# Will this change to a Trainium2 kernel pass its check?

The kernel runs 3 model parts in a row (granite350, mixerl, yuan) on the 8 cores of one Trainium2 chip. It is written with Tile and Bass and kept as a source tree under src/, which a build step joins into one file. The check builds it, runs it in the instruction-level simulator with the race detector on, and compares the outputs with a reference. The source before the change passes.

## The change

~~~diff
--- a/src/common/arena.py
+++ b/src/common/arena.py
@@ -2,7 +2,7 @@
 from src.common.isa import BANK, BF, F32, P
 CONSTS = {
     "ident": ((128,), BF), "mask": ((128,), BF), "mask_t": ((2, 128), BF), "ones": ((128,), F32), "neg": ((128,), F32),
-    "onesb": ((128,), BF), "negb": ((128,), BF), "half": ((8,), F32), "blank": ((512,), BF), "rows": ((128,), BF), "cols": ((60,), F32),
+    "onesb": ((128,), BF), "negb": ((128,), BF), "half": ((8,), F32), "blank": ((512,), BF), "rows": ((128,), BF), "cols": ((28,), F32),
 }
 GRANITE_W = {"g_wo": ((8, 128), BF), "g_wgu": ((8, 512), BF), "g_wd": ((2, 1024), BF)}
 MIXER_W = {"m_wtu": ((3, 512), BF), "m_wtd": ((4, 384), BF), "m_wup": ((8, 512), BF), "m_wdn": ((4, 1024), BF), "m_row": ((5, 128), BF), "m_vec": ((5, 128), BF)}
@@ -12,7 +12,7 @@
     "g_y": ((8, 128), BF), "m_y": ((3, 128), BF), "part": ((3, 1024), BF), "parts": ((3, 8, 128), BF),
 }
 GRANITE_FRONT = {
-    "g_x": ((8, 1024), BF), "g_wqkv": ((8, 256), BF), "g_cs": ((8, 2, 32), BF),     "g_rstd": ((8,), F32), "g_junk": ((1024,), BF), "g_xt": ((2, 8, 128), BF), "g_ss": ((8,), F32), "g_csr": ((2, 32), F32), "g_t1": ((3, 2, 32), F32), "g_t2": ((3, 2, 32), F32),
+    "g_x": ((8, 1024), BF), "g_wqkv": ((8, 256), BF), "g_gain": ((8,), BF), "g_ga": ((8,), F32), "g_cs": ((8, 2, 32), BF),     "g_rstd": ((8,), F32), "g_junk": ((1024,), BF), "g_xt": ((2, 8, 128), BF), "g_ss": ((8,), F32), "g_csr": ((2, 32), F32), "g_t1": ((3, 2, 32), F32), "g_t2": ((3, 2, 32), F32),
     "g_qk": ((2, 192), BF), "g_q": ((8, 2, 128), BF), "g_k": ((1024,), BF), "g_v": ((8, 66), BF), "g_nmx": ((2, 2), F32),
     "g_nm": ((2,), BF), "g_p": ((8, 2, 128), BF), "g_rs": ((2,), F32), "g_mixn": ((128,), BF),
 }
--- a/src/common/columns.py
+++ b/src/common/columns.py
@@ -1,15 +1,13 @@
 from src.common.isa import BF
-ROWS = {"g_a": 0, "g_m": 32, "b_tu": 33, "b_td": 37, "b_up": 40, "y_g": 44}
-GROUPS = [(0, 8), (32, 60)]
-COUNT = 60
-def turn(k, g, bank, at):
+ROWS = {"g_m": 0, "b_tu": 1, "b_td": 5, "b_up": 8, "y_g": 12}
+COUNT = 28
+def turn(k, bank, at):
     nc, m = k.nc, k.t
     pe, act, dve, pool = at
-    a, b = GROUPS[g]
-    turned = bank[:].bitcast(BF)[:, 0 : b - a]
-    nc.tensor.transpose(turned, m.rows[a:b, :], m.ident[a:b, a:b]).then_inc(k.pe, 1)
+    turned = bank[:].bitcast(BF)[:, 0:COUNT]
+    nc.tensor.transpose(turned, m.rows[0:COUNT, :], m.ident[0:COUNT, 0:COUNT]).then_inc(k.pe, 1)
     nc.vector.wait_ge(k.pe, pe + 1)
-    nc.vector.tensor_copy(m.cols[:, a:b], turned).then_inc(k.dve, 1)
+    nc.vector.tensor_copy(m.cols[:], turned).then_inc(k.dve, 1)
     return pe + 1, act, dve + 1, pool
 def col(k, name, i=0):
     return k.t.cols[:, ROWS[name] + i : ROWS[name] + i + 1]
--- a/src/common/consts.py
+++ b/src/common/consts.py
@@ -23,11 +23,8 @@
     nc.vector.wait_ge(k.dve, dve + 6)
     nc.vector.memset(t.g_k[64:65, :], 1.0).then_inc(k.dve, 1)
     nc.vector.memset(t.g_v[:, :, 64:65], 1.0).then_inc(k.dve, 1)
-    nc.gpsimd.memset(t.g_yall0[:], 0.0).then_inc(k.pool, 1)
-    nc.gpsimd.memset(t.m_yall[:], 0.0).then_inc(k.pool, 1)
-    nc.vector.memset(t.g_yall1[:], 0.0).then_inc(k.dve, 1)
     left["ident"], left["masks"], left["operands"] = (k.pool, pool + 2), (k.pool, pool + 5), (k.dve, dve + 9)
-    return pe, act, dve + 10, pool + 7
+    return pe, act, dve + 9, pool + 5
 def fill(k, n, at, left):
     nc = k.nc
     if at[0] == 0:
@@ -36,4 +33,7 @@
     for _ in range(n):
         nc.tensor.matmul(k.banks[FILLED][:], lhsT=k.t.blank[:, 0:128], rhs=k.t.blank[:], start=True, stop=True)
     return at
+def clear(k, i, at, left):
+    k.nc.vector.memset((k.t.g_yall0, k.t.g_yall1, k.t.m_yall)[i][:], 0.0).then_inc(k.dve, 1)
+    return at[0], at[1], at[2] + 1, at[3]
 
--- a/src/common/home.py
+++ b/src/common/home.py
@@ -3,7 +3,7 @@
 ARMS = 128
 ENGINES = (16, 16, 16, 16, 8, 8, 8, 8)
 TOTAL = sum(ENGINES)
-def send(k, sends, before):
+def send(k, sends):
     g = k.nc.gpsimd
     for arm in g.switch_core_id(n=ARMS):
         rank = arm.logical % CORES
@@ -12,5 +12,12 @@
         for ready, slots, block, landed in sends:
             g.wait_ge(*ready)
             g.remote_dma(slots[:, rank], block, landed, k.posted, home.peer_pid, home.peer_routing_id, home.peer_dma_mask)
-        g.wait_ge(k.posted, (before + len(sends)) * ENGINES[rank])
+def landed(k, waits, posts):
+    g = k.nc.gpsimd
+    for arm in g.switch_core_id(n=ARMS):
+        rank = arm.logical % CORES
+        for sem, count in waits if rank == 0 else ():
+            g.wait_ge(sem, count * TOTAL)
+        if posts:
+            g.wait_ge(k.posted, posts * ENGINES[rank])
 
--- a/src/common/kit.py
+++ b/src/common/kit.py
@@ -13,5 +13,7 @@
     k.y0_in, k.y2_in = ([nc.alloc_semaphore(f"{n}{i}") for i in range(2)] for n in ("y0_in", "y2_in"))
     k.y1_in, k.h2_in, k.yt_in = (nc.alloc_semaphore(n) for n in ("y1_in", "h2_in", "yt_in"))
     k.fold = nc.alloc_semaphore("fold")
+    k.shown = {n: tc.alloc_semaphore(f"shown {n}", fresh=True) for n in ("g_yall0", "g_yall1", "m_yall", "y_yall0", "y_yall1")}
+    k.end = tc.alloc_semaphore("end", fresh=True)
     return k
 
--- a/src/granite350/front.py
+++ b/src/granite350/front.py
@@ -9,7 +9,7 @@
     nc.tensor.wait_ge(*left["ident"])
     nc.tensor.wait_ge(k.load[f"x{t}"], 16)
     nc.tensor.wait_ge(*left["bank", bank])
-    group.turn(nc, b, [m.g_x[:, t, c * P : c * P + P] for c in range(8)], m.ident).then_inc(k.pe, 1)
+    group.turn(nc, b, [m.g_x[:, t, c::8] for c in range(8)], m.ident).then_inc(k.pe, 1)
     if t % 2 == 0:
         nc.vector.wait_ge(k.pe, pe + 1)
         nc.vector.tensor_copy(to, b).then_inc(k.dve, 1)
--- a/src/granite350/plan.py
+++ b/src/granite350/plan.py
@@ -16,11 +16,11 @@
         return [(f"x{t}", None, m.g_x[:, t], g["x"][t * P : t * P + P]) for t in tiles]
     def row(to, name):
         src = k.ins[name].rearrange("(c p) -> c p", p=P)
-        return "g_a" if to == "g_a" else "rows", None, m.rows[ROWS[to] : ROWS[to] + src.shape[0], :], src
+        return "rows", None, m.rows[ROWS[to] : ROWS[to] + src.shape[0], :], src
     yield from x(0)
-    yield row("g_a", "granite350_g_a")
+    yield "g_a", None, m.g_gain[:], g["g_a"].rearrange("(p c) -> p c", p=P)
     for n, a, b in (("w_q", 0, 128), ("w_k", 128, 192), ("w_v", 192, 256)):
-        yield "w_qkv", None, m.g_wqkv[:, :, a:b], rows(n)
+        yield "w_qkv", None, m.g_wqkv[:, :, a:b], g[n].rearrange("(p c) n -> p c n", p=P)
     for i, n in enumerate(("cos", "sin")):
         yield "cs", None, m.g_cs[:, :, i], rows(n)
     yield from x(1)
--- a/src/granite350/prepare.py
+++ b/src/granite350/prepare.py
@@ -3,21 +3,21 @@
 from src.common.isa import A
 def fold(k, at, left):
     nc, m = k.nc, k.t
-    nc.tensor.wait_ge(*left["ident"])
-    nc.tensor.wait_ge(k.load["g_a"], 16)
-    pe, act, dve, pool = columns.turn(k, 0, k.banks[PEAKS], at)
-    left["bank", PEAKS] = (k.dve, dve)
+    pe, act, dve, pool = at
+    nc.vector.wait_ge(k.load["g_a"], 16)
+    nc.vector.tensor_copy(m.g_ga[:], m.g_gain[:]).then_inc(k.dve, 1)
     nc.vector.wait_ge(k.load["w_qkv"], 48)
-    nc.vector.wait_ge(k.dve, dve)
+    nc.vector.wait_ge(k.dve, dve + 1)
     for c in range(8):
-        nc.vector.tensor_scalar(out=m.g_wqkv[:, c], in0=m.g_wqkv[:, c], scalar1=columns.col(k, "g_a", c), scalar2=None, op0=A.mult).then_inc(k.dve, 1)
-    left["w_qkv"] = (k.dve, dve + 8)
-    return pe, act, dve + 8, pool
+        nc.vector.tensor_scalar(out=m.g_wqkv[:, c], in0=m.g_wqkv[:, c], scalar1=m.g_ga[:, c : c + 1], scalar2=None, op0=A.mult).then_inc(k.dve, 1)
+    left["w_qkv"] = (k.dve, dve + 9)
+    return pe, act, dve + 9, pool
 def others(k, at, left):
     nc = k.nc
+    nc.tensor.wait_ge(*left["ident"])
     nc.tensor.wait_ge(k.load["rows"], 80)
     nc.tensor.wait_ge(*left["bank", PEAKS])
-    at = columns.turn(k, 1, k.banks[PEAKS], at)
+    at = columns.turn(k, k.banks[PEAKS], at)
     left["columns"] = left["bank", PEAKS] = (k.dve, at[2])
     return at
 
--- a/src/main.py
+++ b/src/main.py
@@ -1,5 +1,5 @@
-from src import schedule
-from src.common import arena, exchange, home, kit
+from src import outputs, schedule
+from src.common import arena, exchange, kit
 from src.granite350 import plan as granite_plan
 from src.mixerl import plan as mixer_plan
 from src.yuan import plan as yuan_plan
@@ -9,18 +9,14 @@
     nc = tc.nc
     with arena.slab_of(nc):
         k = kit.open_kit(tc, ins, [*granite_plan.SETS, *mixer_plan.SETS, *yuan_plan.SETS])
-        m = k.t
-        with tc.tile_critical(name="layers"):
+        tensors = {name: x[:] for name, x in vars(k.t).items()}
+        done = {(sem, 1): [tensors.pop(name)] for name, sem in k.shown.items()}
+        done[k.end, 5] = [*tensors.values(), *(b[:] for b in k.banks)]
+        with tc.tile_critical(name="layers", done=done):
             schedule.run(k)
-            for sem, count in ((k.y2_in[0], 2 * exchange.PIECE), (k.y2_in[1], 2 * exchange.PIECE), (k.sent, 39 * exchange.PIECE), (k.told, 22 * exchange.CREDIT)):
-                nc.gpsimd.wait_ge(sem, count)
-            for arm in nc.gpsimd.switch_core_id(n=home.ARMS):
-                if arm.logical % 8 == 0:
-                    for sem in (*k.y0_in, k.y1_in):
-                        nc.gpsimd.wait_ge(sem, home.TOTAL)
-        for (a, b), tiles in zip(granite_plan.OUT, (m.g_yall0, m.g_yall1)):
-            nc.sync.dma_start(out=outs[0].rearrange("(t p) (r d) -> p r t d", p=128, r=8)[:, :, a:b], in_=tiles[:].rearrange("p r (t d) -> p r t d", d=128))
-        nc.sync.dma_start(out=outs[1].rearrange("(t p) (r d) -> p r t d", p=128, r=8), in_=m.m_yall[:].rearrange("p r (t d) -> p r t d", d=128))
-        for i, tiles in enumerate((m.y_yall0, m.y_yall1)):
-            nc.sync.dma_start(out=outs[2][i * 128 : i * 128 + 128], in_=tiles[:].rearrange("p h r d -> p (h r d)"))
+            nc.gpsimd.wait_ge(k.sent, 39 * exchange.PIECE)
+            nc.gpsimd.wait_ge(k.told, 22 * exchange.CREDIT)
+            for engine in (nc.tensor, nc.scalar, nc.vector, nc.gpsimd, nc.sync):
+                engine.drain().then_inc(k.end, 1)
+        outputs.store(k, outs)
 
--- a/src/order.py
+++ b/src/order.py
@@ -1,25 +1,26 @@
 ORDER = [
-    ("consts",), ("squares", 0), ("fill", 7), ("turn", 0), ("scales", 0), ("squares", 1), ("prepare",), ("scales", 1), ("turn", 1), ("project", 0), ("project", 1),
-    ("others",), ("squares", 2), ("split", 0), ("split", 1), ("squares", 4), ("peak", 0, 0), ("turn", 2), ("turn", 3), ("scales", 2), ("row", 0),
-    ("project", 2), ("weights", 0), ("peak", 1, 0), ("squares", 3), ("scales", 3), ("row", 1), ("split", 2), ("norm", 0), ("scales", 4),
-    ("project", 3), ("turn", 4), ("mix", 0), ("weights", 1), ("peak", 2, 0), ("norm", 1), ("peak", 2, 1), ("squares", 6), ("squares", 5),
-    ("split", 3), ("send", 0), ("project", 4), ("row", 2), ("scales", 6), ("scales", 5), ("peak", 3, 0), ("mix", 1), ("weights", 2), ("peak", 3, 1),
-    ("split", 4), ("norm", 2), ("turn", 5), ("resid", 0), ("turn", 6), ("row", 3), ("mix", 2), ("send", 1), ("rturn", 0), ("project", 5),
-    ("peak", 4, 0), ("weights", 3), ("send", 2), ("squares", 7), ("split", 5), ("norm", 3), ("peak", 4, 1), ("resid", 1), ("peak", 4, 2),
-    ("rturn", 1), ("gate", 0), ("peak", 4, 3), ("turn", 7), ("project", 6), ("scales", 7), ("hturn", 0), ("mix", 3), ("send", 3), ("row", 4),
-    ("resid", 2), ("down", 0), ("peak", 5, 0), ("project", 7), ("split", 6), ("peak", 5, 1), ("rturn", 2), ("gate", 1), ("peak", 5, 2),
-    ("weights", 4), ("norm", 4), ("peak", 5, 3), ("hturn", 1), ("resid", 3), ("mix", 4), ("row", 5), ("gate", 2), ("send", 4), ("peak", 6, 0),
-    ("split", 7), ("down", 1), ("peak", 6, 1), ("hturn", 2), ("rturn", 3), ("peak", 6, 2), ("add", 0), ("fold", 0), ("down", 2), ("peak", 6, 3),
-    ("weights", 5), ("row", 6), ("resid", 4), ("peak", 7, 0), ("norm", 5), ("add", 1), ("peak", 7, 1), ("add", 2), ("peak", 7, 2), ("fold", 1),
-    ("mix", 5), ("peak", 7, 3), ("fold", 2), ("weights", 6), ("mstat", 0, 1), ("row", 7), ("mstat", 0, 0), ("send", 5), ("mstat", 0, 2), ("norm", 6),
-    ("resid", 5), ("rturn", 4), ("mix", 6), ("mvec",), ("weights", 7), ("mcenter", 0), ("mscale", 0), ("norm", 7), ("fold", 3), ("mup",), ("mix", 7),
-    ("gate", 3), ("mdn", 0), ("fold", 4), ("mdn", 1), ("mstat", 1, 0), ("send", 6), ("send", 7), ("hturn", 3), ("mdn", 2), ("mstat", 1, 1),
-    ("mstat", 1, 2), ("down", 3), ("gate", 4), ("rturn", 5), ("hturn", 4), ("mcenter", 1), ("mscale", 1), ("add", 3), ("mout",), ("fold", 5),
-    ("down", 4), ("resid", 6), ("gate", 5), ("fold", 6), ("resid", 7), ("fold", 7), ("rturn", 6), ("mcup", 0), ("mcup", 1), ("mcup", 3), ("hturn", 5),
-    ("mcup", 2), ("mcdn", 0), ("mbias",), ("add", 4), ("rturn", 7), ("mcdn", 1), ("gate", 6), ("mcdn", 2), ("madd", 0), ("down", 5), ("mhand", 0),
-    ("madd", 1), ("hturn", 6), ("mhand", 1), ("down", 6), ("gate", 7), ("hturn", 7), ("madd", 2), ("down", 7), ("add", 5), ("add", 6), ("add", 7),
-    ("yscale", 0), ("ygate", 0, 0), ("home", 0), ("yhid", 0, 0), ("yscale", 1), ("ygate", 0, 1), ("yhid", 0, 1), ("ygate", 1, 1), ("yturn", 0),
-    ("ygate", 1, 0), ("yhid", 1, 0), ("yhid", 1, 1), ("ydn", 0, 0), ("yturn", 1), ("ydn", 0, 1), ("ydn", 1, 0), ("yadd", 0, 0), ("home", 1),
-    ("ydn", 1, 1), ("yadd", 1, 0), ("yadd", 0, 1), ("yadd", 1, 1),
+  ("consts",), ("squares", 0), ("fill", 7), ("turn", 0), ("scales", 0), ("squares", 1), ("prepare",), ("scales", 1), ("turn", 1), ("project", 0), ("project", 1),
+  ("others",), ("squares", 2), ("split", 0), ("split", 1), ("squares", 4), ("peak", 0, 0), ("turn", 2), ("turn", 3), ("scales", 2), ("row", 0),
+  ("project", 2), ("weights", 0), ("peak", 1, 0), ("squares", 3), ("scales", 3), ("row", 1), ("split", 2), ("norm", 0), ("scales", 4),
+  ("project", 3), ("turn", 4), ("mix", 0), ("weights", 1), ("peak", 2, 0), ("norm", 1), ("peak", 2, 1), ("squares", 6), ("squares", 5),
+  ("split", 3), ("send", 0), ("project", 4), ("row", 2), ("scales", 6), ("scales", 5), ("peak", 3, 0), ("mix", 1), ("weights", 2), ("peak", 3, 1),
+  ("split", 4), ("norm", 2), ("turn", 5), ("clear", 0), ("resid", 0), ("turn", 6), ("row", 3), ("mix", 2), ("send", 1), ("rturn", 0), ("project", 5),
+  ("peak", 4, 0), ("weights", 3), ("send", 2), ("squares", 7), ("split", 5), ("norm", 3), ("peak", 4, 1), ("clear", 1), ("resid", 1), ("peak", 4, 2),
+  ("rturn", 1), ("gate", 0), ("peak", 4, 3), ("turn", 7), ("project", 6), ("scales", 7), ("hturn", 0), ("mix", 3), ("send", 3), ("row", 4),
+  ("clear", 2), ("resid", 2), ("down", 0), ("peak", 5, 0), ("project", 7), ("split", 6), ("peak", 5, 1), ("rturn", 2), ("gate", 1), ("peak", 5, 2),
+  ("weights", 4), ("norm", 4), ("peak", 5, 3), ("hturn", 1), ("resid", 3), ("mix", 4), ("row", 5), ("gate", 2), ("send", 4), ("peak", 6, 0),
+  ("split", 7), ("down", 1), ("peak", 6, 1), ("hturn", 2), ("rturn", 3), ("peak", 6, 2), ("add", 0), ("fold", 0), ("down", 2), ("peak", 6, 3),
+  ("weights", 5), ("row", 6), ("resid", 4), ("peak", 7, 0), ("norm", 5), ("add", 1), ("peak", 7, 1), ("add", 2), ("peak", 7, 2), ("fold", 1),
+  ("mix", 5), ("peak", 7, 3), ("fold", 2), ("weights", 6), ("mstat", 0, 1), ("row", 7), ("mstat", 0, 0), ("send", 5), ("mstat", 0, 2), ("norm", 6),
+  ("resid", 5), ("rturn", 4), ("mix", 6), ("mvec",), ("weights", 7), ("home", 0), ("mcenter", 0), ("mscale", 0), ("norm", 7), ("fold", 3), ("mup",), ("mix", 7),
+  ("gate", 3), ("mdn", 0), ("fold", 4), ("mdn", 1), ("mstat", 1, 0), ("send", 6), ("send", 7), ("hturn", 3), ("mdn", 2), ("mstat", 1, 1),
+  ("mstat", 1, 2), ("down", 3), ("gate", 4), ("rturn", 5), ("hturn", 4), ("mcenter", 1), ("mscale", 1), ("add", 3), ("mout",), ("fold", 5),
+  ("down", 4), ("resid", 6), ("gate", 5), ("fold", 6), ("resid", 7), ("fold", 7), ("rturn", 6), ("mcup", 0), ("mcup", 1), ("mcup", 3), ("hturn", 5),
+  ("mcup", 2), ("mcdn", 0), ("mbias",), ("add", 4), ("rturn", 7), ("mcdn", 1), ("gate", 6), ("mcdn", 2), ("madd", 0), ("down", 5), ("mhand", 0),
+  ("madd", 1), ("hturn", 6), ("mhand", 1), ("down", 6), ("gate", 7), ("hturn", 7), ("madd", 2), ("down", 7), ("add", 5), ("add", 6), ("add", 7), ("home", 1), ("show", 0),
+  ("yscale", 0), ("ygate", 0, 0), ("yhid", 0, 0), ("yscale", 1), ("ygate", 0, 1), ("yhid", 0, 1), ("ygate", 1, 1), ("yturn", 0),
+  ("ygate", 1, 0), ("yhid", 1, 0), ("yhid", 1, 1), ("ydn", 0, 0), ("yturn", 1), ("ydn", 0, 1), ("ydn", 1, 0), ("yadd", 0, 0), 
+  ("ydn", 1, 1), ("show", 1), ("yadd", 1, 0), ("yadd", 0, 1), ("yadd", 1, 1),
+ ("show", 2),
 ]
 
--- a/src/outputs.py
+++ b/src/outputs.py
@@ -1,12 +1,33 @@
 from src.common import home
+from src.common.exchange import PIECE
 from src.granite350.plan import OUT
 def send(k, g, at, left):
     m, flat = k.t, lambda x: x.rearrange("p t n -> p (t n)")
     if g == 0:
-        home.send(k, [(left["y0", OUT[0][1] - 1], m.g_yall0, flat(m.g_y[:, OUT[0][0] : OUT[0][1]]), k.y0_in[0])], 0)
+        home.send(k, [(left["y0", OUT[0][1] - 1], m.g_yall0, flat(m.g_y[:, OUT[0][0] : OUT[0][1]]), k.y0_in[0])])
     else:
         a, b = OUT[1]
-        last = max(left["y0", t] for t in range(a, b)), max(left["y1", i] for i in range(3))
-        home.send(k, [(last[0], m.g_yall1, flat(m.g_y[:, a:b]), k.y0_in[1]), (last[1], m.m_yall, flat(m.m_y[:]), k.y1_in)], 1)
+        last = max((left["y0", t] for t in range(a, b)), key=lambda x: x[1]), max((left["y1", i] for i in range(3)), key=lambda x: x[1])
+        home.send(k, [(last[0], m.g_yall1, flat(m.g_y[:, a:b]), k.y0_in[1]), (last[1], m.m_yall, flat(m.m_y[:]), k.y1_in)])
     return at
+def show(k, g, at, left):
+    inc = k.nc.gpsimd.sem_inc
+    if g == 0:
+        home.landed(k, [(k.y0_in[0], 1)], 0)
+        inc(k.shown["g_yall0"], 1)
+    elif g == 1:
+        home.landed(k, [(k.y0_in[1], 1), (k.y1_in, 1)], 3)
+        inc(k.shown["g_yall1"], 1)
+        inc(k.shown["m_yall"], 1)
+    else:
+        for i in range(2):
+            k.nc.gpsimd.wait_ge(k.y2_in[i], 2 * PIECE)
+            inc(k.shown[f"y_yall{i}"], 1)
+    return at
+def store(k, outs):
+    m, by_core = k.t, lambda out: out.rearrange("(t p) (r d) -> p r t d", p=128, r=8)
+    for out, (a, b), slots in ((outs[0], OUT[0], m.g_yall0), (outs[0], OUT[1], m.g_yall1), (outs[1], (0, 3), m.m_yall)):
+        k.nc.sync.dma_start(out=by_core(out)[:, :, a:b], in_=slots[:].rearrange("p r (t d) -> p r t d", d=128))
+    for i, slots in enumerate((m.y_yall0, m.y_yall1)):
+        k.nc.sync.dma_start(out=outs[2][i * 128 : i * 128 + 128], in_=slots[:].rearrange("p h r d -> p (h r d)"))
 
--- a/src/schedule.py
+++ b/src/schedule.py
@@ -4,9 +4,9 @@
 from src.mixerl import channels, finish as mixer_finish, norm, plan as mixer_plan, prepare as mixer_prepare, tokens
 from src.yuan import down, fold, gate, plan as yuan_plan
 STEPS = {
-    "consts": consts.emit, "fill": consts.fill, "prepare": prepare.fold, "others": prepare.others, "squares": scales.squares, "scales": scales.scales, "turn": front.turn, "project": front.project, "split": front.split,
+    "consts": consts.emit, "fill": consts.fill, "clear": consts.clear, "prepare": prepare.fold, "others": prepare.others, "squares": scales.squares, "scales": scales.scales, "turn": front.turn, "project": front.project, "split": front.split,
     "peak": attend.peak, "row": attend.row, "weights": attend.weights, "norm": attend.norm, "mix": attend.mix, "send": output.send_mix,
-    "resid": output.residual, "rturn": output.turn, "gate": ffn.gate, "hturn": ffn.turn, "down": ffn.down, "add": granite_finish.add, "home": outputs.send,
+    "resid": output.residual, "rturn": output.turn, "gate": ffn.gate, "hturn": ffn.turn, "down": ffn.down, "add": granite_finish.add, "home": outputs.send, "show": outputs.show,
     "mvec": mixer_prepare.spread, "mstat": norm.stats, "mcenter": norm.center, "mscale": norm.scale, "mup": tokens.up, "mdn": tokens.down,
     "mout": channels.hand_out, "mbias": channels.add_bias, "mcup": channels.up, "mcdn": channels.down, "madd": mixer_finish.add,
     "mhand": mixer_finish.hand_over,
~~~

## Review

The change touches src/common/arena.py, the memory layout. This read asks where g_gain, g_ga, cols, g_yall0, g_yall1 and m_yall are placed and which tiles may share their bytes.

~~~text
$ cat -n src/common/arena.py | sed -n '1,65p'
1	from types import SimpleNamespace
2	from src.common.isa import BANK, BF, F32, P
3	CONSTS = {
4	    "ident": ((128,), BF), "mask": ((128,), BF), "mask_t": ((2, 128), BF), "ones": ((128,), F32), "neg": ((128,), F32),
5	    "onesb": ((128,), BF), "negb": ((128,), BF), "half": ((8,), F32), "blank": ((512,), BF), "rows": ((128,), BF), "cols": ((60,), F32),
6	}
7	GRANITE_W = {"g_wo": ((8, 128), BF), "g_wgu": ((8, 512), BF), "g_wd": ((2, 1024), BF)}
8	MIXER_W = {"m_wtu": ((3, 512), BF), "m_wtd": ((4, 384), BF), "m_wup": ((8, 512), BF), "m_wdn": ((4, 1024), BF), "m_row": ((5, 128), BF), "m_vec": ((5, 128), BF)}
9	YUAN_W = {"y_w": ((8, 1376), BF), "y_wd": ((6, 2048), BF), "y_stage": ((2, 1376), BF), "y_fold": ((2, 688), F32)}
10	KEPT = {
11	    "m_bs": ((2, 3, 6), F32), "m_bg": ((2, 8, 18), F32), "g_yall0": ((8, 384), BF), "g_yall1": ((8, 640), BF), "m_yall": ((8, 384), BF),
12	    "g_y": ((8, 128), BF), "m_y": ((3, 128), BF), "part": ((3, 1024), BF), "parts": ((3, 8, 128), BF),
13	}
14	GRANITE_FRONT = {
15	    "g_x": ((8, 1024), BF), "g_wqkv": ((8, 256), BF), "g_cs": ((8, 2, 32), BF),     "g_rstd": ((8,), F32), "g_junk": ((1024,), BF), "g_xt": ((2, 8, 128), BF), "g_ss": ((8,), F32), "g_csr": ((2, 32), F32), "g_t1": ((3, 2, 32), F32), "g_t2": ((3, 2, 32), F32),
16	    "g_qk": ((2, 192), BF), "g_q": ((8, 2, 128), BF), "g_k": ((1024,), BF), "g_v": ((8, 66), BF), "g_nmx": ((2, 2), F32),
17	    "g_nm": ((2,), BF), "g_p": ((8, 2, 128), BF), "g_rs": ((2,), F32), "g_mixn": ((128,), BF),
18	}
19	GRANITE_FFN = {
20	    "g_xs": ((8, 128), BF), "g_mix": ((8, 128), BF), "g_mixg": ((3, 8, 128), BF), "g_x1n": ((8, 128), F32), "g_x1b": ((2, 128), BF),
21	    "g_junk1": ((8, 128), BF), "g_x1": ((8, 65), F32), "g_x1g": ((3, 8, 65), F32), "g_hr": ((8,), F32), "g_cc": ((8,), F32),
22	    "g_th": ((256,), F32), "g_tmp": ((256,), F32), "g_hid": ((256,), BF), "g_hidt": ((2, 128), BF),
23	}
24	MIXER = {
25	    "m_mv": ((3, 2), F32), "m_rs": ((3,), F32), "m_h": ((3, 128), F32), "m_hb": ((3, 128), BF),
26	    "m_u": ((4, 128), BF), "m_x2": ((3, 128), F32), "m_h2t": ((384,), BF), "m_h2g": ((8, 384), BF), "m_hid": ((4, 384), BF),
27	    "m_junk": ((2, 128), BF), "y_t": ((130,), F32), "y_g": ((8, 130), F32),
28	}
29	YUAN = {
30	    "y_hr": ((2,), F32), "y_cc": ((2,), F32), "y_th": ((2, 688), F32), "y_tmp": ((2, 688), F32), "y_hid": ((2, 688), BF),
31	    "y_hidt": ((2, 6, 128), BF), "y_y": ((2, 2, 128), BF), "y_yall0": ((2, 8, 128), BF), "y_yall1": ((2, 8, 128), BF),
32	}
33	LAYOUT = [
34	    ("consts", CONSTS, None), ("granite_w", GRANITE_W, None), ("mixer_w", MIXER_W, None), ("yuan_w", YUAN_W, None), ("kept", KEPT, None),
35	    ("front", GRANITE_FRONT, None), ("ffn", GRANITE_FFN, None), ("mixer", MIXER, "front"), ("yuan", YUAN, "ffn"),
36	]
37	SIZE = {BF: 2, F32: 4}
38	FRONT, PEAKS, WEIGHTS, MIXED, GATE = (0, 1), 2, (3, 4), 5, (6, 7)
39	HIDDEN, MIXED_UP = (0, 1, 2, 3), (4, 5)
40	FILLED = 2
41	def bytes_of(shape, dtype):
42	    n = SIZE[dtype]
43	    for d in shape:
44	        n *= d
45	    return (n + 31) // 32 * 32
46	def offsets():
47	    base, end, out = {}, 0, {}
48	    for region, tensors, on in LAYOUT:
49	        at = base[region] = end if on is None else base[on]
50	        for name, (shape, dtype) in tensors.items():
51	            out[name] = at
52	            at += bytes_of(shape, dtype)
53	        end = max(end, at)
54	    return out, end
55	def slab_of(nc):
56	    return nc.sbuf_tensor("slab", [P, offsets()[1] // 4], F32)
57	def open_slab(nc):
58	    table, size = offsets()
59	    start = nc.sbuf_base - size
60	    assert start % 32 == 0
61	    return SimpleNamespace(
62	        **{name: nc.alloc_sbuf_tensor_at(name, [P, *shape], dtype, offset=start + table[name])
63	           for _, tensors, _ in LAYOUT for name, (shape, dtype) in tensors.items()})
64	def open_banks(nc):
65	    return [nc.alloc_psum_tensor(f"bank{i}", [P, BANK], F32) for i in range(8)]
~~~

Lines 10 to 36 place g_yall0, g_yall1 and m_yall in the kept region with no overlay, mixer tiles over the front region, and y_yall0 and y_yall1 over the ffn region. This read of front.py asks how g_x, g_xt and g_wqkv pair their channel chunks, as the change alters the transposed slices.

~~~text
$ cat -n src/granite350/front.py | sed -n '1,61p'
1	from src.common import pe as group
2	from src.common.arena import FRONT
3	from src.common.isa import A, BF, P
4	def turn(k, t, at, left):
5	    nc, m = k.nc, k.t
6	    pe, act, dve, pool = at
7	    bank = FRONT[t % 2]
8	    b, to = k.banks[bank][:].bitcast(BF), m.g_xt[:, t % 2].rearrange("p c n -> p (c n)")
9	    nc.tensor.wait_ge(*left["ident"])
10	    nc.tensor.wait_ge(k.load[f"x{t}"], 16)
11	    nc.tensor.wait_ge(*left["bank", bank])
12	    group.turn(nc, b, [m.g_x[:, t, c * P : c * P + P] for c in range(8)], m.ident).then_inc(k.pe, 1)
13	    if t % 2 == 0:
14	        nc.vector.wait_ge(k.pe, pe + 1)
15	        nc.vector.tensor_copy(to, b).then_inc(k.dve, 1)
16	        left["x turned", t] = left["bank", bank] = (k.dve, dve + 1)
17	        return pe + 1, act, dve + 1, pool
18	    nc.scalar.wait_ge(k.pe, pe + 1)
19	    nc.scalar.copy(to, b).then_inc(k.act, 1)
20	    left["x turned", t] = left["bank", bank] = (k.act, act + 1)
21	    return pe + 1, act + 1, dve, pool
22	def project(k, t, at, left):
23	    nc, m = k.nc, k.t
24	    pe, act, dve, pool = at
25	    bank = FRONT[t % 2]
26	    qkv = k.banks[bank][:, 0:256]
27	    rstd = m.g_rstd[:, t : t + 1]
28	    nc.tensor.wait_ge(*left["x turned", t])
29	    nc.tensor.wait_ge(*left["w_qkv"])
30	    group.product(nc, qkv, [(m.g_xt[:, t % 2, c], m.g_wqkv[:, c]) for c in range(8)]).then_inc(k.pe, 1)
31	    nc.vector.wait_ge(*left["rstd", t])
32	    if t == 0:
33	        nc.vector.wait_ge(k.load["cs"], 32)
34	    nc.vector.tensor_scalar(out=m.g_csr[:], in0=m.g_cs[:, t], scalar1=rstd, scalar2=None, op0=A.mult).then_inc(k.dve, 1)
35	    nc.vector.wait_ge(k.pe, pe + 1)
36	    nc.vector.tensor_scalar(out=m.g_v[:, t, 0:64], in0=qkv[:, 192:256], scalar1=rstd, scalar2=None, op0=A.mult).then_inc(k.dve, 1)
37	    z = qkv[:, 0:192].rearrange("p (h s n) -> p h s n", h=3, s=2)
38	    cos = m.g_csr[:, 0:1].unsqueeze(1).broadcast_to([P, 3, 2, 32])
39	    sin = m.g_csr[:, 1:2].broadcast_to([P, 3, 32])
40	    nc.vector.wait_ge(k.dve, dve + 1)
41	    nc.vector.tensor_tensor(out=m.g_t1[:], in0=z, in1=cos, op=A.mult).then_inc(k.dve, 1)
42	    nc.vector.tensor_tensor(out=m.g_t2[:, :, 0], in0=z[:, :, 1], in1=sin, op=A.mult).then_inc(k.dve, 1)
43	    nc.vector.tensor_tensor(out=m.g_t2[:, :, 1], in0=z[:, :, 0], in1=sin, op=A.mult).then_inc(k.dve, 1)
44	    qk = m.g_qk[:, t % 2].rearrange("p (h s n) -> p h s n", h=3, s=2)
45	    nc.vector.wait_ge(k.dve, dve + 4)
46	    nc.vector.tensor_tensor(out=qk[:, :, 0], in0=m.g_t1[:, :, 0], in1=m.g_t2[:, :, 0], op=A.subtract).then_inc(k.dve, 1)
47	    nc.vector.wait_ge(k.dve, dve + 5)
48	    nc.vector.tensor_tensor(out=qk[:, :, 1], in0=m.g_t1[:, :, 1], in1=m.g_t2[:, :, 1], op=A.add).then_inc(k.dve, 1)
49	    left["v", t], left["rotated", t] = (k.dve, dve + 2), (k.dve, dve + 7)
50	    return pe + 1, act, dve + 7, pool
51	def split(k, t, at, left):
52	    nc, m = k.nc, k.t
53	    pe, act, dve, pool = at
54	    bank = k.banks[FRONT[t % 2]][:].bitcast(BF)
55	    nc.tensor.wait_ge(*left["rotated", t])
56	    group.turn(nc, bank, [m.g_qk[:, t % 2, h * 64 : h * 64 + 64] for h in range(3)], m.ident).then_inc(k.pe, 1)
57	    nc.scalar.wait_ge(k.pe, pe + 1)
58	    nc.scalar.copy(m.g_q[0:64, t].rearrange("p h n -> p (h n)"), bank[0:64, 0:256]).then_inc(k.act, 1)
59	    nc.scalar.copy(m.g_k[0:64, t * P : t * P + P], bank[0:64, 256:384]).then_inc(k.act, 1)
60	    left["qk", t] = left["bank", FRONT[t % 2]] = (k.act, act + 2)
61	    return pe + 1, act + 2, dve, pool
~~~

This read of plan.py asks what rows does with the weight rows and which SETS counts the g_a and rows loads carry.

~~~text
$ cat -n src/granite350/plan.py | sed -n '1,38p'
1	import concourse.bass as bass
2	from src.common.columns import ROWS
3	from src.common.isa import P
4	ALL, QUADS = ("core_a", "core_b", "hbm"), ("core_a", "core_b")
5	SPEC = {
6	    "granite350_w_q": (None, ALL), "granite350_w_k": (None, QUADS), "granite350_w_v": (None, QUADS), "granite350_w_o": (None, ALL),
7	    "granite350_w_gate": (None, ALL), "granite350_w_up": (None, ALL), "granite350_w_down": (ALL, None), "granite350_g_m": (ALL,),
8	}
9	OUT = [(0, 3), (3, 8)]
10	SETS = {"w_qkv": 3, "g_a": 1, "cs": 2, "xs": 1, "rows": 5, "w_o": 1, "w_gu": 2, "w_d": 1, **{f"x{t}": 1 for t in range(8)}}
11	def loads(k):
12	    m = k.t
13	    g = {n[len("granite350_") :]: v for n, v in k.ins.items() if n.startswith("granite350_")}
14	    rows = lambda name: g[name].rearrange("(c p) n -> p c n", p=P)
15	    def x(*tiles):
16	        return [(f"x{t}", None, m.g_x[:, t], g["x"][t * P : t * P + P]) for t in tiles]
17	    def row(to, name):
18	        src = k.ins[name].rearrange("(c p) -> c p", p=P)
19	        return "g_a" if to == "g_a" else "rows", None, m.rows[ROWS[to] : ROWS[to] + src.shape[0], :], src
20	    yield from x(0)
21	    yield row("g_a", "granite350_g_a")
22	    for n, a, b in (("w_q", 0, 128), ("w_k", 128, 192), ("w_v", 192, 256)):
23	        yield "w_qkv", None, m.g_wqkv[:, :, a:b], rows(n)
24	    for i, n in enumerate(("cos", "sin")):
25	        yield "cs", None, m.g_cs[:, :, i], rows(n)
26	    yield from x(1)
27	    core = k.nc.sync.partition_id()
28	    yield "xs", None, m.g_xs[:], rows("x")[:, :, bass.ds(core * P, P)]
29	    yield from x(2)
30	    for to, n in (("g_m", "granite350_g_m"), ("b_tu", "mixerl_b_tu0"), ("b_td", "mixerl_b_td0"), ("b_up", "mixerl_b_c0up"), ("y_g", "yuan_g_m")):
31	        yield row(to, n)
32	    yield "w_o", None, m.g_wo[:], rows("w_o")
33	    yield from x(3, 4)
34	    for n, a in (("w_gate", 0), ("w_up", 256)):
35	        yield "w_gu", None, m.g_wgu[:, :, a : a + 256], rows(n)
36	    yield from x(5, 6)
37	    yield "w_d", None, m.g_wd[:], rows("w_down")
38	    yield from x(7)
~~~

g_x and g_wqkv now both pair channel 8p+c. The hazards are left y1 picked by count, done semantics, clears against arrivals, pool blocking, strided transposes, and repacked offsets. This search asks how tile_critical and done are defined.

~~~text
$ grep -rnE 'tile_critical|fresh|done\b.*(:|=)|def sem_inc|def drain|def alloc_semaphore' lib/concourse
(library or docs, not printed)
~~~

The order list, the sends and the local writes decide whether a shown increment comes too early. This search asks for each writer and reader of the cleared or shown tiles, of posted and of the arrival semaphores in src/.

~~~text
$ grep -rnE 'yall|y0_in|y1_in|y2_in|posted|g_y\b|m_y\b|"y1"|"y0"|g_xt|g_x\b|k\.sent|k\.told' src
src/main.py:15:            for sem, count in ((k.y2_in[0], 2 * exchange.PIECE), (k.y2_in[1], 2 * exchange.PIECE), (k.sent, 39 * exchange.PIECE), (k.told, 22 * exchange.CREDIT)):
src/main.py:19:                    for sem in (*k.y0_in, k.y1_in):
src/main.py:21:        for (a, b), tiles in zip(granite_plan.OUT, (m.g_yall0, m.g_yall1)):
src/main.py:23:        nc.sync.dma_start(out=outs[1].rearrange("(t p) (r d) -> p r t d", p=128, r=8), in_=m.m_yall[:].rearrange("p r (t d) -> p r t d", d=128))
src/main.py:24:        for i, tiles in enumerate((m.y_yall0, m.y_yall1)):
src/outputs.py:6:        home.send(k, [(left["y0", OUT[0][1] - 1], m.g_yall0, flat(m.g_y[:, OUT[0][0] : OUT[0][1]]), k.y0_in[0])], 0)
src/outputs.py:9:        last = max(left["y0", t] for t in range(a, b)), max(left["y1", i] for i in range(3))
src/outputs.py:10:        home.send(k, [(last[0], m.g_yall1, flat(m.g_y[:, a:b]), k.y0_in[1]), (last[1], m.m_yall, flat(m.m_y[:]), k.y1_in)], 1)
src/common/kit.py:8:    k.sent, k.told, k.posted = (nc.alloc_semaphore(n) for n in ("sent", "told", "posted"))
src/common/kit.py:13:    k.y0_in, k.y2_in = ([nc.alloc_semaphore(f"{n}{i}") for i in range(2)] for n in ("y0_in", "y2_in"))
src/common/kit.py:14:    k.y1_in, k.h2_in, k.yt_in = (nc.alloc_semaphore(n) for n in ("y1_in", "h2_in", "yt_in"))
src/common/arena.py:11:    "m_bs": ((2, 3, 6), F32), "m_bg": ((2, 8, 18), F32), "g_yall0": ((8, 384), BF), "g_yall1": ((8, 640), BF), "m_yall": ((8, 384), BF),
src/common/arena.py:12:    "g_y": ((8, 128), BF), "m_y": ((3, 128), BF), "part": ((3, 1024), BF), "parts": ((3, 8, 128), BF),
src/common/arena.py:15:    "g_x": ((8, 1024), BF), "g_wqkv": ((8, 256), BF), "g_cs": ((8, 2, 32), BF),     "g_rstd": ((8,), F32), "g_junk": ((1024,), BF), "g_xt": ((2, 8, 128), BF), "g_ss": ((8,), F32), "g_csr": ((2, 32), F32), "g_t1": ((3, 2, 32), F32), "g_t2": ((3, 2, 32), F32),
src/common/arena.py:31:    "y_hidt": ((2, 6, 128), BF), "y_y": ((2, 2, 128), BF), "y_yall0": ((2, 8, 128), BF), "y_yall1": ((2, 8, 128), BF),
src/common/home.py:14:            g.remote_dma(slots[:, rank], block, landed, k.posted, home.peer_pid, home.peer_routing_id, home.peer_dma_mask)
src/common/home.py:15:        g.wait_ge(k.posted, (before + len(sends)) * ENGINES[rank])
src/common/consts.py:26:    nc.gpsimd.memset(t.g_yall0[:], 0.0).then_inc(k.pool, 1)
src/common/consts.py:27:    nc.gpsimd.memset(t.m_yall[:], 0.0).then_inc(k.pool, 1)
src/common/consts.py:28:    nc.vector.memset(t.g_yall1[:], 0.0).then_inc(k.dve, 1)
src/common/exchange.py:3:    sent = k.nc.gpsimd.remote_dma_broadcast_einops(out, mine, remote_sem=landed, local_sem=k.sent, repeat=pattern, sizes=sizes or None)
src/common/exchange.py:6:    sent = k.nc.gpsimd.remote_dma_broadcast_einops(out, mine, remote_sem=landed, local_sem=k.sent, rearrange="R p (S f) -> S p R f")
src/common/exchange.py:9:    given = k.nc.gpsimd.remote_sem_update_broadcast(remote_sem=sem, local_sem=k.told)
src/granite350/front.py:8:    b, to = k.banks[bank][:].bitcast(BF), m.g_xt[:, t % 2].rearrange("p c n -> p (c n)")
src/granite350/front.py:12:    group.turn(nc, b, [m.g_x[:, t, c * P : c * P + P] for c in range(8)], m.ident).then_inc(k.pe, 1)
src/granite350/front.py:30:    group.product(nc, qkv, [(m.g_xt[:, t % 2, c], m.g_wqkv[:, c]) for c in range(8)]).then_inc(k.pe, 1)
src/granite350/plan.py:16:        return [(f"x{t}", None, m.g_x[:, t], g["x"][t * P : t * P + P]) for t in tiles]
src/granite350/finish.py:9:    nc.vector.scalar_tensor_tensor(out=m.g_y[:, t], in0=k.banks[GATE[0]][:, 0:P], scalar=RESIDUAL, in1=m.g_x1n[:, t], op0=A.mult, op1=A.add).then_inc(k.dve, 1)
src/granite350/finish.py:10:    left["y0", t] = left["bank", GATE[0]] = (k.dve, dve + 1)
src/granite350/scales.py:9:    nc.scalar.activation(out=m.g_junk[:], in_=m.g_x[:, t], func=F.Square, scale=2.0**-5, accum_out=m.g_ss[:, t : t + 1]).then_inc(k.act, 1)
src/mixerl/tokens.py:33:    nc.vector.scalar_tensor_tensor(out=m.m_x2[:, i], in0=b, scalar=columns.col(k, "b_td", i), in1=m.g_y[:, i], op0=A.add, op1=A.add).then_inc(k.dve, 1)
src/mixerl/norm.py:5:    return k.t.g_y if n == 0 else k.t.m_x2
src/mixerl/norm.py:9:    nc.vector.wait_ge(*left["y0" if n == 0 else "x2", i])
src/mixerl/finish.py:10:    nc.vector.tensor_tensor(out=m.m_y[:, i], in0=k.banks[bank][:, 0:P], in1=m.m_x2[:, i], op=A.add).then_inc(k.dve, 1)
src/mixerl/finish.py:11:    left["y1", i] = left["bank", bank] = (k.dve, dve + 1)
src/mixerl/finish.py:19:    nc.tensor.wait_ge(*left["y1", i])
src/mixerl/finish.py:21:    group.turn(nc, b, [m.m_y[:, i]], m.ident).then_inc(k.pe, 1)
src/mixerl/finish.py:22:    nc.scalar.wait_ge(*left["y1", i])
src/mixerl/finish.py:23:    nc.scalar.activation(out=m.m_junk[:, i], in_=m.m_y[:, i], func=F.Square, scale=2.0**-4, accum_out=m.y_t[:, P + i : P + i + 1]).then_inc(k.act, 1)
src/yuan/down.py:20:    nc.vector.tensor_tensor(out=m.y_y[:, i, h], in0=k.banks[bank][:, 0:P], in1=m.m_y[:, i], op=A.add).then_inc(k.dve, 1)
(41 lines in all)
~~~

The home step picks the y1 entry with the greatest count. This read asks which engine semaphore each left y1 entry carries.

~~~text
$ cat -n src/mixerl/finish.py | sed -n '1,31p'
1	from src.common import exchange, parts, pe as group
2	from src.common.arena import HIDDEN, MIXED_UP
3	from src.common.isa import A, BF, F, P
4	def add(k, i, at, left):
5	    nc, m = k.nc, k.t
6	    bank = MIXED_UP[i % 2]
7	    pe, act, dve, pool = parts.collect(k, parts.MIXER[i], at, bank, left)
8	    nc.vector.wait_ge(*left["x2 + b"])
9	    nc.vector.wait_ge(k.pe, pe)
10	    nc.vector.tensor_tensor(out=m.m_y[:, i], in0=k.banks[bank][:, 0:P], in1=m.m_x2[:, i], op=A.add).then_inc(k.dve, 1)
11	    left["y1", i] = left["bank", bank] = (k.dve, dve + 1)
12	    parts.release(k, parts.MIXER[i], left)
13	    return pe, act, dve + 1, pool
14	def hand_over(k, i, at, left):
15	    nc, m = k.nc, k.t
16	    pe, act, dve, pool = at
17	    bank = HIDDEN[i]
18	    b = k.banks[bank][:].bitcast(BF)[:, 0:P]
19	    nc.tensor.wait_ge(*left["y1", i])
20	    nc.tensor.wait_ge(*left["bank", bank])
21	    group.turn(nc, b, [m.m_y[:, i]], m.ident).then_inc(k.pe, 1)
22	    nc.scalar.wait_ge(*left["y1", i])
23	    nc.scalar.activation(out=m.m_junk[:, i], in_=m.m_y[:, i], func=F.Square, scale=2.0**-4, accum_out=m.y_t[:, P + i : P + i + 1]).then_inc(k.act, 1)
24	    nc.vector.wait_ge(k.pe, pe + 1)
25	    nc.vector.tensor_copy(m.y_t[:, i * 64 : i * 64 + 64].bitcast(BF), b).then_inc(k.dve, 1)
26	    left["bank", bank] = (k.dve, dve + 1)
27	    if i == 1:
28	        nc.gpsimd.wait_ge(k.act, act + 1)
29	        nc.gpsimd.wait_ge(k.dve, dve + 1)
30	        exchange.gather(k, m.y_g[:], m.y_t[:], k.yt_in)
31	    return pe + 1, act + 1, dve + 1, pool
~~~

Left y0 and y1 entries are both on k.dve, so picking by count is sound. This read of open_sends.py asks which rule it enforces on remote sends.

~~~text
$ cat -n lib/concourse/open_sends.py | sed -n '1,60p'
(library or docs, not printed)
~~~

The rules of done are still open. This search asks where docs/ describe done= of tile_critical.

~~~text
$ grep -rnE 'done=|done\[|switch_core_id|sem_inc' docs
(library or docs, not printed)
~~~

docs/trainium-docs/programming-models/02-tile.md lines 118 to 160 describe done, and open_sends.py leaves it to the kernel, within one stretch of hand-written code, to put a ring reset after the waits for the sends of that stretch. This read asks what listing, values and sems done demands, and which accesses it orders.

~~~text
$ cat -n docs/trainium-docs/programming-models/02-tile.md | sed -n '118,166p'
(library or docs, not printed)
~~~

By 02-tile.md line 160, the drains stay, with a warning, if done= omits a tensor written in the context or one placed by alloc_sbuf_tensor_at, or if the body has a sem_clear or dma_reset; by line 163, the compile stops if listed memory other than a tile overlaps a pool or any tensor outside its aliases. The posting order matters for parts as well. This read of parts.py asks which Pool waits and sends spread, collect and release make, since home 0 now sits ahead of many of them.

~~~text
$ cat -n src/common/parts.py | sed -n '1,30p'
1	from src.common import exchange, pe as group
2	from src.common.isa import P
3	SLOTS, PIECES = 3, 15
4	GRANITE, MIXER, YUAN = (0, 1, 2, 3, 4, 8, 9, 10), (5, 6, 7), (11, 12, 13, 14)
5	def spread(k, q, at, banks, left):
6	    nc, s = k.nc, q % SLOTS
7	    pe, act, dve, pool = at
8	    if q >= SLOTS:
9	        nc.vector.wait_ge(k.parts_ok[s], exchange.CREDIT * (q // SLOTS))
10	        nc.scalar.wait_ge(k.parts_ok[s], exchange.CREDIT * (q // SLOTS))
11	    nc.vector.wait_ge(k.pe, pe - 1)
12	    nc.vector.tensor_copy(k.t.part[:, s, 0:512], k.banks[banks[0]][:]).then_inc(k.dve, 1)
13	    nc.scalar.wait_ge(k.pe, pe)
14	    nc.scalar.copy(k.t.part[:, s, 512:1024], k.banks[banks[1]][:]).then_inc(k.act, 1)
15	    left["bank", banks[0]], left["bank", banks[1]] = (k.dve, dve + 1), (k.act, act + 1)
16	    nc.gpsimd.wait_ge(k.dve, dve + 1)
17	    nc.gpsimd.wait_ge(k.act, act + 1)
18	    exchange.scatter(k, k.t.parts[:, s], k.t.part[:, s], k.parts_in[s])
19	    return pe, act + 1, dve + 1, pool
20	def collect(k, q, at, bank, left):
21	    nc, s = k.nc, q % SLOTS
22	    nc.tensor.wait_ge(k.parts_in[s], exchange.PIECE * (q // SLOTS + 1))
23	    nc.tensor.wait_ge(*left["bank", bank])
24	    group.total(nc, k.banks[bank][:, 0:P], k.t.parts[:, s], k.t.ident).then_inc(k.pe, 1)
25	    left["parts read", q] = (k.pe, at[0] + 1)
26	    return at[0] + 1, at[1], at[2], at[3]
27	def release(k, q, left):
28	    if q + SLOTS < PIECES:
29	        k.nc.gpsimd.wait_ge(*left["parts read", q])
30	        exchange.credit(k, k.parts_ok[q % SLOTS])
~~~

In parts.py each partial send follows a Pool wait on k.dve, and so the clears that order.py puts earlier on the vector engine. The strided slices reach group.turn. This read of pe.py asks how turn consumes each slice and in which columns of the bank the result lands.

~~~text
$ cat -n src/common/pe.py | sed -n '1,13p'
1	def product(nc, out, pairs):
2	    for i, (lhs, rhs) in enumerate(pairs):
3	        last = nc.tensor.matmul(out, lhsT=lhs, rhs=rhs, start=i == 0, stop=i == len(pairs) - 1)
4	    return last
5	def turn(nc, out, blocks, ident):
6	    at = 0
7	    for b in blocks:
8	        rows, cols = b.shape
9	        last = nc.tensor.transpose(out[0:cols, at : at + rows], b, ident[0:rows, 0:rows])
10	        at += rows
11	    return last
12	def total(nc, out, parts, ident):
13	    return product(nc, out, [(ident[:], parts[:, r]) for r in range(8)])
~~~

Each part is sent behind waits on k.dve and k.act, and turn lays slices in list order. The slab alias rule and the ring reset rule were not settled by the lines read. Does the changed kernel pass the check?

## Verdict

1. The change permutes the contraction channels, loads g_a directly, issues three clears later and all on DVE (two were on Pool), sends home earlier, and replaces exit drains by done=.
2. Values: g_x[:, t, c::8], w "(p c) n" and g_a "(p c)" all pair channel 8p+c; front.py line 30 multiplies matching chunks. The ROWS loads fill rows 0 to 27.
3. Memory: the mixer overlay ends at 20128 bytes, below the end of g_wqkv at 20480; the new tiles begin there, so its sharing is unchanged.
4. Clears: each precedes resid 0, 1 or 2 on DVE. A later part leaves only after a wait on k.dve (parts.py line 16), and the other cores' add steps need it before home. Each core's home waits on k.dve past its clears, ahead of shown.
5. Counts: y0 and y1 are both on k.dve (granite350/finish.py line 10, mixerl/finish.py line 11), so picking by count is sound. Arrival and posted waits take full totals.
6. Blocking: home 0 follows add 2; home 1 follows add 7 and madd 2; show needs no later step of another core.
7. done=: shown rises once outside the arms, end five times, and the tensors and banks are listed.
8. Weighing most, and open: whether listing tensors over the slab is refused (02-tile.md line 163), and the ring reset rule. The slab is neither written nor listed, and posted, sent and told are waited before the Pool drain, so likely neither fires.

Forecast: passes.

## The check

~~~text
tile_stack_granite350_mixerl_yuan.py: 37 modules, 1038 lines
Relative error of output 0 in the simulator: 1.579e-03
Relative error of output 1 in the simulator: 3.309e-03
Relative error of output 2 in the simulator: 4.403e-03
1 passed
~~~

## What the pass rests on

The run printed 1 passed, with largest relative error 4.403e-03, so the changed kernel passes; the two open library rules did not fire. This read asks for the exact arrival waits in show, as the early stores rest on them.

~~~text
$ cat -n src/outputs.py | sed -n '1,33p'
1	from src.common import home
2	from src.common.exchange import PIECE
3	from src.granite350.plan import OUT
4	def send(k, g, at, left):
5	    m, flat = k.t, lambda x: x.rearrange("p t n -> p (t n)")
6	    if g == 0:
7	        home.send(k, [(left["y0", OUT[0][1] - 1], m.g_yall0, flat(m.g_y[:, OUT[0][0] : OUT[0][1]]), k.y0_in[0])])
8	    else:
9	        a, b = OUT[1]
10	        last = max((left["y0", t] for t in range(a, b)), key=lambda x: x[1]), max((left["y1", i] for i in range(3)), key=lambda x: x[1])
11	        home.send(k, [(last[0], m.g_yall1, flat(m.g_y[:, a:b]), k.y0_in[1]), (last[1], m.m_yall, flat(m.m_y[:]), k.y1_in)])
12	    return at
13	def show(k, g, at, left):
14	    inc = k.nc.gpsimd.sem_inc
15	    if g == 0:
16	        home.landed(k, [(k.y0_in[0], 1)], 0)
17	        inc(k.shown["g_yall0"], 1)
18	    elif g == 1:
19	        home.landed(k, [(k.y0_in[1], 1), (k.y1_in, 1)], 3)
20	        inc(k.shown["g_yall1"], 1)
21	        inc(k.shown["m_yall"], 1)
22	    else:
23	        for i in range(2):
24	            k.nc.gpsimd.wait_ge(k.y2_in[i], 2 * PIECE)
25	            inc(k.shown[f"y_yall{i}"], 1)
26	    return at
27	def store(k, outs):
28	    m, by_core = k.t, lambda out: out.rearrange("(t p) (r d) -> p r t d", p=128, r=8)
29	    for out, (a, b), slots in ((outs[0], OUT[0], m.g_yall0), (outs[0], OUT[1], m.g_yall1), (outs[1], (0, 3), m.m_yall)):
30	        k.nc.sync.dma_start(out=by_core(out)[:, :, a:b], in_=slots[:].rearrange("p r (t d) -> p r t d", d=128))
31	    for i, slots in enumerate((m.y_yall0, m.y_yall1)):
32	        k.nc.sync.dma_start(out=outs[2][i * 128 : i * 128 + 128], in_=slots[:].rearrange("p h r d -> p (h r d)"))
~~~

Lines 16 and 17 of src/outputs.py wait on Pool for y0_in[0] before the increment that releases the store of g_yall0. This trial swaps the two lines and keeps the wait. Does the check then see the store run against the arrivals?

The wait for k.y0_in[0] at line 16 of src/outputs.py stands before the increment of shown g_yall0 at line 17. On the rank 0 core it makes the store of g_yall0 wait until the remote transfers of home 0 from all eight ranks have landed. With done=, the store follows that increment and no longer the exit drains. If the increment comes first, nothing orders the store's read of g_yall0 on core 0 against those remote writes, so the race detector should report a RaceCondition between the output DMA and a remote write.

~~~diff
--- a/src/outputs.py
+++ b/src/outputs.py
@@ -13,8 +13,8 @@
 def show(k, g, at, left):
     inc = k.nc.gpsimd.sem_inc
     if g == 0:
+        inc(k.shown["g_yall0"], 1)
         home.landed(k, [(k.y0_in[0], 1)], 0)
-        inc(k.shown["g_yall0"], 1)
     elif g == 1:
         home.landed(k, [(k.y0_in[1], 1), (k.y1_in, 1)], 3)
         inc(k.shown["g_yall1"], 1)
~~~

Data race: the build should succeed, and the race detector should report a RaceCondition on g_yall0, likely on worker 1, between the output store on the sync queue and a remote DMA of home 0.

~~~text
tile_stack_granite350_mixerl_yuan.py: 37 modules, 1038 lines
E   concourse.bass_interp.WorkerRaceCondition: Worker process crashed during simulation: 1 (exit code 1)
E   Worker 1 raised bass_rust.RaceCondition: Multi-core race on timed_kernel/g_yall0_120: prior op issued by core 0, current op issued by core 0 (detected on core 0)
E   READ(timed_kernel/g_yall0_120) without proper synchronization with prior op WRITE(timed_kernel/g_yall0_120) that updates y0_in0 to 16, but this READ only waited on y0_in0 >= 0. The current op is SDMA packets on HWDGE queue of SP (qSPDynamicHW) engines 0,1,2,3,4,5,6,7,8,9,10,11,12,13,14,15 (#103 on engine 0).
E   Prior Instruction I-1751 :  PL RemoteDMAHostgenTriggerAnt wait:S[dve]>=159 out=[dt.bfloat16@timed_kernel/g_yall0_120_set:[[3072, 128], [1, 384]]] in=[dt.bfloat16@timed_kernel/g_y_123_set:[[1024, 128], [1, 384]]] local_sem_update=SyncUpdate(sync_type='semaphore', id=137, ant_name='posted', update_mode='sem-add-imm', update_value=16, update_reg=None) dma_engine_masks=[65535] alu_ops=[0] n_srcs=[1] n_dsts=[1] dst_core_ids=[4] dst_routing_ids=[0] dst_write_sems=[158] dst_write_sem_names=['y0_in0'] src_core_ids=[256] src_read_sems=[256] src_read_sem_names=['']  layer=timed_kernel
E   Current Instruction I-4336 :  SP DMACopy wait:S[shown g_yall0]>=1 out=[dt.bfloat16@out_0_set:[[128, 1024], [131072, 3], [1, 128]]] in=[dt.bfloat16@timed_kernel/g_yall0_120_set:[[3072, 128], [128, 24], [1, 128]]] queue=qSPDynamicHW mode=Copy oob_is_err=True cce_op=AluOpType.bypass single_packet=False ant_dge_precooked=False  update:S[DMAHW0_88]+=16 layer=timed_kernel
E   Prior WRITE AP: PhysicalAccessPattern(ap=[[3072, 128], [1, 384]], offset=0, dtype=dt.bfloat16, dynamic_ap_info=None, memref='timed_kernel/g_yall0_120', memsetref='timed_kernel/g_yall0_120_set', shape_register=None, bass_ap=None)
E   Current READ AP: PhysicalAccessPattern(ap=[[3072, 128], [128, 24], [1, 128]], offset=0, dtype=dt.bfloat16, dynamic_ap_info=None, memref='timed_kernel/g_yall0_120', memsetref='timed_kernel/g_yall0_120_set', shape_register=None, bass_ap=None)
E   Shadow view of prior WRITE:661
E   Shadow view of current READ:974
E   Prior Instruction Traceback:
E     File "test_sim_stack_granite350_mixerl_yuan.py", line 1161, in test_tile_stack_granite350_mixerl_yuan
E       _rtest()
E     File "test_sim_stack_granite350_mixerl_yuan.py", line 867, in test_tile_stack_granite350_mixerl_yuan
E       _ret = tile_stack_granite350_mixerl_yuan_kernel(tc, ins, outs)
E     File "src/main.py:16, in tile_stack_granite350_mixerl_yuan_kernel
E       schedule__run(k)
E     File "src/schedule.py:23, in schedule__run
E       at = schedule__STEPS[what](k, *args, at, left)
E     File "src/outputs.py:7, in outputs__send
E       common_home__send(k, [(left["y0", granite350_plan__OUT[0][1] - 1], m.g_yall0, flat(m.g_y[:, granite350_plan__OUT[0][0] : granite350_plan__OUT[0][1]]), k.y0_in[0])])
E     File "src/common/home.py:14, in common_home__send
E       g.remote_dma(slots[:, rank], block, landed, k.posted, home.peer_pid, home.peer_routing_id, home.peer_dma_mask)
E   Current Instruction Traceback:
E     File "test_sim_stack_granite350_mixerl_yuan.py", line 1161, in test_tile_stack_granite350_mixerl_yuan
E       _rtest()
E     File "test_sim_stack_granite350_mixerl_yuan.py", line 867, in test_tile_stack_granite350_mixerl_yuan
E       _ret = tile_stack_granite350_mixerl_yuan_kernel(tc, ins, outs)
E     File "src/main.py:21, in tile_stack_granite350_mixerl_yuan_kernel
E       outputs__store(k, outs)
E     File "src/outputs.py:30, in outputs__store
E       k.nc.sync.dma_start(out=by_core(out)[:, :, a:b], in_=slots[:].rearrange("p r (t d) -> p r t d", d=128))
E   caused by RuntimeError: in instruction I-4336: OpDebugInfo(OpDebugInfoData { op_name: None, tensorizer_id: None, filename: Some("tile_stack_granite350_mixerl_yuan.py"), lineno: Some(128), bass_funcname: Some("outputs__store"), kernel_name: Some("test_tile_stack_granite350_mixerl_yuan:timed_kernel"), 
1 failed
~~~

## Why

In src/outputs.py, show makes Pool on rank 0 wait until y0_in[0] reaches home.TOTAL before it increments shown g_yall0, and the sync-queue store of g_yall0 waits for shown g_yall0 to reach 1. The changed kernel passed with the wait first. With the two lines swapped, worker 1 raised RaceCondition: the store read g_yall0 without synchronization with the remote write of home 0 that updates y0_in0 to 16. The runs do not isolate the moved clears, the permuted channels, the later posted wait or the waits ahead of the other shown increments. In the source before the change and in the version that passed, the full y0_in[0] wait on rank 0 stood ahead of whatever let the g_yall0 store start; the swapped version, where the release came first, raced.

Read before the verdict: src/common/arena.py:1-65, src/granite350/front.py:1-61, src/granite350/plan.py:1-38, src/mixerl/finish.py:1-31, lib/concourse/open_sends.py:1-60, docs/trainium-docs/programming-models/02-tile.md:118-166, src/common/parts.py:1-30, src/common/pe.py:1-13.
